# Will this change to a Trainium2 kernel pass its check?

The kernel runs 3 model parts in a row (mamba780, stable3, mt5d) on the 8 cores of one Trainium2 chip. It is written with Tile and Bass and kept as a source tree under src/, which a build step joins into one file. The check builds it, runs it in the instruction-level simulator with the race detector on, and compares the outputs with a reference. The source before the change passes.

## The change

~~~diff
--- a/src/common/stream.py
+++ b/src/common/stream.py
@@ -1,7 +1,7 @@
 from concourse import bass
 from src.common.types import BF, BYTES, P
 DEPTH = 12
-BETWEEN, BESIDE = 5, 2
+SHALLOW = 5
 PIECE = 170_000
 LONGEST = 2560
 def rows_by_block(src, width):
--- a/src/mamba780/outproj.py
+++ b/src/mamba780/outproj.py
@@ -38,9 +38,8 @@
         mine = w.x[:, bass.ds(core.pid * c.COLS, c.COLS)]
         nc.vector.scalar_tensor_tensor(y[:], ps[:], r[:], mine, op0=ALU.mult, op1=ALU.add)
         self.exchange.send(y[:])
+        nc.gpsimd.dma_start(out=core.outs[0][:, :], in_=y0[:, : c.D])
         return y0
     def repeat(self):
         self.core.nc.gpsimd.tensor_copy(self.y0[:, c.D :], self.y0[:, : c.TWICE])
-    def store(self):
-        self.core.nc.sync.dma_start(out=self.core.outs[0][:, :], in_=self.y0[:, : c.D], max_dma_last_dim=768)
 
--- a/src/mt5d/layer.py
+++ b/src/mt5d/layer.py
@@ -5,7 +5,7 @@
 from src.mt5d import config as c
 from src.mt5d.blocks import SLOTS
 def cross_half(core, w, x, keys, values, heads):
-    columns = norm.Columns(core, w, x, 1, 7, "t_hc")
+    columns = norm.Columns(core, w, x, 1, 7, "t_hc", BF)
     queries = attention.Queries(core, columns.gained, w.w["cq"], SLOTS, 1, "t_cqps")
     warm = Warmer(core, 0, "cross")
     warm.run(4, 128)
@@ -22,27 +22,21 @@
     mixed = attention.Attention(core, w, heads, c.MB, P, ((3, 5), 1, 7, 0), "t_ca").run(scores, value)
     weight = lambda j, m: w.w["co"][:, j * c.D + m * P : j * c.D + (m + 1) * P]
     return attention.add_projection(core, w, x, mixed, weight, SLOTS, 3, "t_x2")
-def mlp_half(core, w, x, far, stores):
+def mlp_half(core, w, x, far):
     t, n = w.acts.tile, CORES * c.HB * c.T
     every_h = t([P, CORES, c.KD * c.MINE], BF, name="t_everyh")
-    every_r = t([P, CORES, c.MINE], F32, name="t_everyr")
     every_x = t([P, CORES, c.KD * c.MINE], F32, name="t_everyx")
     hidden = t([P, n + c.PAD], BF, name="t_everyhid")
     core.nc.gpsimd.memset(hidden[:, n:], 0.0)
     rows = core.arena.over("t_wqkv", [c.T, CORES, c.COLS], BF, name="t_everyy")
     by_sender = hidden[:, :n].rearrange("p (r f) -> p r f", r=CORES)
-    exchange = Exchange(core, every_h[:], every_r[:], every_x[:], by_sender, far.buffer()[:], rows[:])
-    columns = norm.Columns(core, w, x, 2, 1, "t_hm")
-    exchange.send(columns.gained[:].rearrange("p j q -> p (j q)"))
-    exchange.send(columns.root()[:])
+    exchange = Exchange(core, every_h[:], every_x[:], by_sender, far.buffer()[:], rows[:])
+    exchange.send(norm.Columns(core, w, x, 2, 1, "t_hm").whole()[:].rearrange("p j q -> p (j q)"))
     exchange.send(x[:].rearrange("p j q -> p (j q)"))
-    core.stream.hold(every_h)
-    for store in stores:
-        store()
     far.part()
+    exchange.send(mlp.hidden(core, w, every_h)[:].rearrange("p m t -> p (m t)"))
+    residual = output.residual(core, w, every_x)
     far.part()
-    exchange.send(mlp.hidden(core, w, every_h, every_r)[:].rearrange("p m t -> p (m t)"))
-    residual = output.residual(core, w, every_x)
     exchange.send(far.own()[:])
     exchange.send(mlp.down(core, w, hidden, residual)[:])
     core.nc.sync.dma_start(out=core.outs[2][:, :], in_=rows[:].rearrange("t r f -> t (r f)"))
--- a/src/mt5d/mlp.py
+++ b/src/mt5d/mlp.py
@@ -1,7 +1,7 @@
 from src.common.matmul import chain
 from src.common.types import ACT, ALU, BF, CORES, F32, P
 from src.mt5d import config as c
-def hidden(core, w, every, root):
+def hidden(core, w, every):
     nc, t = core.nc, w.acts.tile
     parts = {}
     for bank, n in ((4, "gate"), (5, "up")):
@@ -9,14 +9,10 @@
         for m in range(c.HB):
             dst = ps[:, m, :].rearrange("p (r q) -> p r q", q=c.MINE)
             chain(nc, dst, [(w.w[n][:, j, m * P : (m + 1) * P], every[:, :, j * c.MINE : (j + 1) * c.MINE]) for j in range(c.KD)])
-    spread = root[:].rearrange("p r q -> p (r q)").unsqueeze(1).to_broadcast([P, c.HB, c.T])
-    scaled = {}
-    for n in ("gate", "up"):
-        scaled[n] = t([P, c.HB, c.T], F32, name="t_" + n)
-        nc.vector.tensor_tensor(scaled[n][:], parts[n][:], spread, op=ALU.mult)
-    nc.scalar.activation(scaled["gate"][:], scaled["gate"][:], ACT.Gelu_apprx_tanh)
+    act = t([P, c.HB, c.T], F32, name="t_act")
+    nc.scalar.activation(act[:], parts["gate"][:], ACT.Gelu_apprx_tanh)
     out = t([P, c.HB, c.T], BF, name="t_hid")
-    nc.vector.tensor_tensor(out[:], scaled["gate"][:], scaled["up"][:], op=ALU.mult)
+    nc.vector.tensor_tensor(out[:], act[:], parts["up"][:], op=ALU.mult)
     return out
 def down(core, w, every, residual):
     nc, t = core.nc, w.acts.tile
--- a/src/mt5d/norm.py
+++ b/src/mt5d/norm.py
@@ -19,10 +19,10 @@
     nc.vector.tensor_copy(x[:], raw[:, :, bass.ds(core.pid * c.MINE, c.MINE)])
     return h, r, x
 class Columns:
-    def __init__(self, core, w, x, i, bank, name):
+    def __init__(self, core, w, x, i, bank, name, dtype=F32):
         nc, t = core.nc, w.acts.tile
         self.core, self.w, self.bank, self.name = core, w, bank, name
-        self.gained, self.squares = t([P, c.KD, c.MINE], BF, name=name), t([P, c.KD, c.MINE], BF, name=name + "sq")
+        self.gained, self.squares = t([P, c.KD, c.MINE], dtype, name=name), t([P, c.KD, c.MINE], BF, name=name + "sq")
         gain = w.gains[:, i, :].unsqueeze(2).to_broadcast([P, c.KD, c.MINE])
         nc.vector.tensor_tensor(self.gained[:], x[:], gain, op=ALU.mult)
         nc.scalar.activation(self.squares[:], x[:], ACT.Square)
@@ -33,4 +33,9 @@
         r = self.w.acts.tile([P, c.MINE], F32, name=self.name + "r")
         norms.inv_root(core, r[:], ps[:], c.D, c.EPS)
         return r
+    def whole(self):
+        out, r = self.w.acts.tile([P, c.KD, c.MINE], BF, name=self.name + "n"), self.root()
+        spread = r[:].unsqueeze(1).to_broadcast([P, c.KD, c.MINE])
+        self.core.nc.vector.tensor_tensor(out[:], self.gained[:], spread, op=ALU.mult)
+        return out
 
--- a/src/schedule.py
+++ b/src/schedule.py
@@ -1,5 +1,5 @@
 from src.common.consts import Consts
-from src.common.stream import BESIDE, BETWEEN
+from src.common.stream import SHALLOW
 from src.common.warm import Warmer
 from src.handover import Handover
 from src.mamba780 import layer as mamba
@@ -81,7 +81,7 @@
     mix.pairs(0, 8, 4, cached)
     sc.chunk()
     cached.load_last()
-    stream.depth = BETWEEN
+    stream.depth = SHALLOW
     out.load_near()
     sm.row_parts(2, sc.out)
     mix.pairs(8, 8, 6, cached)
@@ -94,21 +94,10 @@
     mix.pairs(24, 8, 4, cached)
     t = mt5_plan.Weights(core, t_gains, handover.mem_side)
     t.load_memory()
-    stream.depth = BESIDE
     t.load_qkv()
     t.load_memory_weights()
-    stream.depth = BETWEEN
     t.load_o(0)
-    stream.depth = BESIDE
     t.load_o(1)
-    stream.depth = BETWEEN
-    t.load_cq()
-    stream.depth = BESIDE
-    t.load_co()
-    t.load_gate_up()
-    t.load_down()
-    for half in range(2):
-        out.load_far(half)
     mix.group_total(2)
     mix.begin(new, new_token.v)
     mix.fold(0, 24)
@@ -127,11 +116,20 @@
     memt = mt5_memory.transposed(core, t)
     m_out.repeat()
     far = oproj.Far(core, s, mixes, out, y0, x2)
+    stream.hold(x2)
+    t.load_cq()
     h, root, x0 = mt5_norm.first(core, t, x2)
     rows = handover.qkv(mt5_self.project(core, t, h, root))
     handover.source(mt5_memory.keys(core, t, memt), mt5_memory.values(core, t, memt))
+    stream.hold(handover.keys)
+    t.load_co()
+    out.load_far(0)
+    t.load_gate_up()
+    t.load_down()
+    out.load_far(1)
+    far.store_near()
     Warmer(core, 7, "qkv").run(6)
     xs = mt5_self.run(core, t, rows, x0, mask, h_self)
     xc = mt5.cross_half(core, t, xs, handover.keys, handover.values, h_cross)
-    mt5.mlp_half(core, t, xc, far, (m_out.store, far.store_near))
+    mt5.mlp_half(core, t, xc, far)
 
~~~

## Review

The change moves the streamed weight loads, drops the root exchange and moves two stores. This read asks how stream.py places the pieces, what depth and hold do, and which queue carries each load.

~~~text
$ cat -n src/common/stream.py | sed -n '1,61p'
1	from concourse import bass
2	from src.common.types import BF, BYTES, P
3	DEPTH = 12
4	BETWEEN, BESIDE = 5, 2
5	PIECE = 170_000
6	LONGEST = 2560
7	def rows_by_block(src, width):
8	    return src.rearrange("(j p) c -> p j c", p=width)
9	def columns(src, core, first, step, width):
10	    return src[:, bass.ds(core.sync_pid * step + first, width)]
11	def small(core, dst, src, engine="scalar"):
12	    return getattr(core.nc, engine).dma_start(out=dst, in_=src)
13	def pieces(dst, src):
14	    size = dst.shape[0] * BYTES[dst.dtype]
15	    for n in dst.shape[1:]:
16	        size *= n
17	    blocks = dst.shape[1] if len(dst.shape) > 2 else 1
18	    parts = min(blocks, -(-size // PIECE))
19	    if parts == 1:
20	        return [(dst, src)]
21	    rows = [slice(blocks * i // parts, blocks * (i + 1) // parts) for i in range(parts)]
22	    return [(dst[:, r, :], src[:, r, :]) for r in rows]
23	class Stream:
24	    def __init__(self, core):
25	        self.core = core
26	        self.sems = [core.tc.alloc_semaphore(f"stream{i}") for i in range(DEPTH)]
27	        self.next, self.depth = 0, DEPTH
28	    def load(self, tile, *loads):
29	        todo = [piece for dst, src in loads for piece in pieces(dst, src)]
30	        done, count = {}, {}
31	        for _ in todo:
32	            sem = self.sems[self.next % self.depth]
33	            self.next += 1
34	            count[sem.num] = count.get(sem.num, 0) + 16
35	            done[sem.num] = sem
36	        values = {(sem, count[num]): [tile] for num, sem in done.items()}
37	        sync, seen = self.core.nc.sync, {}
38	        with self.core.tc.tile_critical(done=values):
39	            first = self.next - len(todo)
40	            for i, (dst, src) in enumerate(todo):
41	                sem = self.sems[(first + i) % self.depth]
42	                if seen.get(sem.num):
43	                    sync.wait_ge(sem, seen[sem.num])
44	                seen[sem.num] = seen.get(sem.num, 0) + 16
45	                sync.dma_start(out=dst, in_=src, max_dma_last_dim=LONGEST).then_inc(sem, 16)
46	    def hold(self, tile):
47	        sync = self.core.nc.sync
48	        sync.keepalive_nop([sync.lower_ap(tile[:])])
49	class Pieces:
50	    def __init__(self, core, region, blocks, per_tile, cols, name):
51	        self.core, self.per_tile = core, per_tile
52	        self.tiles = [region.tile([P, per_tile, cols], BF, name=f"{name}{i}") for i in range(blocks // per_tile)]
53	    def load(self, src, first=0, last=None, beside=None):
54	        for i, tile in list(enumerate(self.tiles))[first:last]:
55	            rows = rows_by_block(src[i * self.per_tile * P : (i + 1) * self.per_tile * P, :], P)
56	            if beside:
57	                small(self.core, tile[:], rows, beside)
58	            else:
59	                self.core.stream.load(tile, (tile[:], rows))
60	    def block(self, k, first, last):
61	        return self.tiles[k // self.per_tile][:, k % self.per_tile, first:last]
~~~

stream.py 32 to 45 puts each piece on one of depth semaphores and on the sync queue. The diff touches the second half of src/schedule.py. This read asks in which order the old code issues the loads, the holds and the stores.

~~~text
$ cat -n src/schedule.py | sed -n '57,136p'
57	    qkv.project(h, folded, 1, range(6))
58	    turned = new_token.queries()
59	    qkv.project(h, folded, 1, range(6, 12))
60	    spread = scores.spread_queries(core, s, tab, turned, kt)
61	    new_token.keys_and_values()
62	    out = stable_plan.Output(core)
63	    sc, sm = scores.CacheScores(core, s, kt, spread), softmax.Softmax(core, s)
64	    mix = values.Mix(core, s, tab, sm.p)
65	    sc.chunk()
66	    sc.chunk()
67	    own = new_token.own_scores()
68	    sm.row_parts(0, sc.out)
69	    kt.pump(7, "avavava", kt.BESIDE)
70	    sm.row_maximum(0, own, 2)
71	    sc.chunk()
72	    sc.chunk()
73	    sm.exponents(0, sc.out, 2)
74	    sm.row_parts(1, sc.out)
75	    kt.pump(CHUNK, "vavav", kt.BESIDE)
76	    sm.row_maximum(1, own, 2)
77	    sc.chunk()
78	    sm.exponents(1, sc.out, 2)
79	    kt.pump(CHUNK, "vavav", kt.BESIDE)
80	    mix.group_total(0)
81	    mix.pairs(0, 8, 4, cached)
82	    sc.chunk()
83	    cached.load_last()
84	    stream.depth = BETWEEN
85	    out.load_near()
86	    sm.row_parts(2, sc.out)
87	    mix.pairs(8, 8, 6, cached)
88	    mix.group_total(1)
89	    sm.row_maximum(2, own, 2)
90	    handover = Handover(core, s)
91	    mix.pairs(16, 8, 3, cached)
92	    sm.exponents(2, sc.out, 2)
93	    new = sm.new_weights(own)
94	    mix.pairs(24, 8, 4, cached)
95	    t = mt5_plan.Weights(core, t_gains, handover.mem_side)
96	    t.load_memory()
97	    stream.depth = BESIDE
98	    t.load_qkv()
99	    t.load_memory_weights()
100	    stream.depth = BETWEEN
101	    t.load_o(0)
102	    stream.depth = BESIDE
103	    t.load_o(1)
104	    stream.depth = BETWEEN
105	    t.load_cq()
106	    stream.depth = BESIDE
107	    t.load_co()
108	    t.load_gate_up()
109	    t.load_down()
110	    for half in range(2):
111	        out.load_far(half)
112	    mix.group_total(2)
113	    mix.begin(new, new_token.v)
114	    mix.fold(0, 24)
115	    mix.pairs(32, 8, 6, cached)
116	    mix.fold(24, 40)
117	    mix.finish(0, 40)
118	    mix.pairs(40, 4, 3, cached)
119	    mix.fold(40, 44)
120	    mix.pairs(44, 4, 4, cached)
121	    mix.fold(44, 48)
122	    mixes = handover.mixes(mix.finish(40, 48))
123	    mask = mt5_self.causal(core, t)
124	    h_self, h_cross = Heads(core, t, PAIRS, "t_qself"), Heads(core, t, SLOTS, "t_qcross")
125	    Warmer(core, 7, "mixes").run(20)
126	    x2 = handover.near(out, y0)
127	    memt = mt5_memory.transposed(core, t)
128	    m_out.repeat()
129	    far = oproj.Far(core, s, mixes, out, y0, x2)
130	    h, root, x0 = mt5_norm.first(core, t, x2)
131	    rows = handover.qkv(mt5_self.project(core, t, h, root))
132	    handover.source(mt5_memory.keys(core, t, memt), mt5_memory.values(core, t, memt))
133	    Warmer(core, 7, "qkv").run(6)
134	    xs = mt5_self.run(core, t, rows, x0, mask, h_self)
135	    xc = mt5.cross_half(core, t, xs, handover.keys, handover.values, h_cross)
136	    mt5.mlp_half(core, t, xc, far, (m_out.store, far.store_near))
~~~

Open hazards: stream counts at depth 5, sync order against hold, offset reuse after moved loads, sends in new order. schedule.py 95 makes t from mt5_plan.Weights. This read asks where t's tiles lie.

~~~text
$ cat -n src/mt5d/plan.py | sed -n '1,57p'
1	from src.common import stream, vectors
2	from src.common.types import BF, CORES, F32, P
3	from src.mt5d import config as c
4	class Gains:
5	    def __init__(self, core):
6	        self.rows = core.consts.keep.tile([3 * c.KD, P], BF, name="t_rows")
7	        for i, n in enumerate(("g_a", "g_c", "g_m")):
8	            stream.small(core, self.rows[i * c.KD : (i + 1) * c.KD, :], vectors.rows_of(core.ins["mt5d_" + n]), "gpsimd")
9	    def columns(self, core):
10	        ps = vectors.columns(core, self.rows, 1, "t_rowps")
11	        outs = [core.consts.keep.tile([P, 3, c.KD], dtype, name=n) for dtype, n in ((BF, "t_gains"), (F32, "t_gains32"))]
12	        for out in outs:
13	            core.nc.vector.tensor_copy(out[:].rearrange("p i j -> p (i j)"), ps[:])
14	        return outs
15	class Weights:
16	    def __init__(self, core, gains, mem_side):
17	        self.core = core
18	        self.region, self.mem_side = core.arena.region("tw"), mem_side
19	        self.acts = core.arena.region("l3")
20	        self.w = {}
21	        self.gains, self.gains32 = gains
22	    def load_qkv(self):
23	        w = self.w["qkv"] = self.region.tile([P, 3, c.KD, c.COLS], BF, name="t_wqkv")
24	        parts = [(w[:, i, :, :], stream.rows_by_block(self._dram(n), P)) for i, n in enumerate("qkv")]
25	        self.core.stream.load(w, *parts)
26	    def load_memory(self):
27	        load = self.core.stream.load
28	        self.mem = self.region.tile([P, c.MB, c.D], BF, name="t_mem")
29	        load(self.mem, (self.mem[:], self.core.ins["mt5d_mem"].rearrange("(p m) d -> p m d", m=c.MB)))
30	    def load_memory_weights(self):
31	        load = self.core.stream.load
32	        for n in ("ck", "cv"):
33	            w = self.w[n] = self.region.tile([P, c.KD, c.SLOT], BF, name="t_w" + n)
34	            load(w, (w[:].rearrange("p j c -> p (j c)"), self._dram(n).rearrange("(p j) c -> p (j c)", p=P)))
35	    def load_o(self, half):
36	        if half == 0:
37	            self.o = stream.Pieces(self.core, self.region, c.KD, c.KD // 2, c.D, "t_wo")
38	        self.o.load(self._dram("o"), first=half, last=half + 1)
39	    def load_co(self):
40	        w = self.w["co"] = self.region.tile([c.SLOT, CORES * c.D], BF, name="t_wco")
41	        self.core.stream.load(w, (w[:].rearrange("p (j c) -> p j c", j=CORES), stream.rows_by_block(self._dram("co"), c.SLOT)))
42	    def load_cq(self):
43	        size = c.KD * c.D
44	        w = self.w["cq"] = self.region.tile([P, size + c.PAD], BF, name="t_wcq")
45	        self.core.nc.gpsimd.memset(w[:, size:], 0.0)
46	        self.core.stream.load(w, (w[:, :size].rearrange("p (j c) -> p j c", j=c.KD), stream.rows_by_block(self._dram("cq"), P)))
47	    def load_gate_up(self):
48	        load = self.core.stream.load
49	        for n in ("gate", "up"):
50	            w = self.w[n] = self.region.tile([P, c.KD, c.HID], BF, name="t_w" + n)
51	            load(w, (w[:], stream.rows_by_block(self._dram(n), P)))
52	    def load_down(self):
53	        load = self.core.stream.load
54	        w = self.w["down"] = self.region.tile([P, CORES * c.HB, c.COLS], BF, name="t_wdown")
55	        load(w, (w[:], stream.rows_by_block(self._dram("down"), P)))
56	    def _dram(self, n):
57	        return self.core.ins["mt5d_w_" + n][:, :]
~~~

plan.py 15 to 55 places the weights in region tw in call order and the activations in region l3; the order of the weight calls is the same in both versions. src/mamba780/outproj.py holds the moved store. This read asks where y0 lies.

~~~text
$ cat -n src/mamba780/outproj.py | sed -n '1,45p'
1	from concourse import bass
2	from src.common import norms
3	from src.common.exchange import BY_RECEIVER, Exchange
4	from src.common.matmul import chain
5	from src.common.types import ALU, AX, BF, CORES, F32, P
6	from src.mamba780 import config as c
7	from src.mamba780.mix import square_sums
8	PER_BANK = 2 * c.COLS
9	BLOCK = c.COLS + 2
10	class Output:
11	    def __init__(self, core, w):
12	        self.core, self.w = core, w
13	        self.every = w.acts.tile([P, CORES, BLOCK], BF, name="m_every")
14	        self.y0 = core.consts.keep.tile([P, c.D + c.TWICE], BF, name="y0")
15	        self.exchange = Exchange(core, self.every[:], self.y0[:, : c.D].rearrange("p (r f) -> p r f", r=CORES))
16	    def send(self, gained, squares):
17	        core, nc = self.core, self.core.nc
18	        own = self.w.acts.tile([P, CORES, BLOCK], BF, name="m_parts")
19	        for b in range(c.D // PER_BANK):
20	            ps = core.arena.bank(4 + b, [P, PER_BANK], name=f"m_yps{b}")
21	            cols = slice(b * PER_BANK, (b + 1) * PER_BANK)
22	            chain(nc, ps[:], [(gained[:, m, :], self.w.w_o[:, m, cols]) for m in range(c.VB)])
23	            if b == 1:
24	                sums = square_sums(core, self.w, squares)
25	                nc.vector.tensor_copy(own[:, :, c.COLS :], sums[:].unsqueeze(1).to_broadcast([P, CORES, 2]))
26	            src = ps[:].rearrange("p (s f) -> p s f", s=2)
27	            (nc.scalar.copy if b % 2 else nc.vector.tensor_copy)(own[:, 2 * b : 2 * b + 2, : c.COLS], src)
28	        self.exchange.send(own[:].rearrange("p s f -> p (s f)"), patterns=[BY_RECEIVER])
29	    def finish(self):
30	        core, w, every, y0 = self.core, self.w, self.every, self.y0
31	        nc, t = core.nc, w.acts.tile
32	        total, r = t([P, 1], F32, name="m_total"), t([P, 1], F32, name="m_r2")
33	        nc.vector.tensor_reduce(total[:], every[:, :, c.COLS :], axis=AX.XY, op=ALU.add)
34	        norms.inv_root(core, r[:], total[:], c.INNER, c.EPS)
35	        ps = core.arena.bank(1, [P, c.COLS], name="m_ysum")
36	        chain(nc, ps[:], [(core.consts.ident[:], every[:, k, : c.COLS]) for k in range(CORES)])
37	        y = t([P, c.COLS], BF, name="m_y")
38	        mine = w.x[:, bass.ds(core.pid * c.COLS, c.COLS)]
39	        nc.vector.scalar_tensor_tensor(y[:], ps[:], r[:], mine, op0=ALU.mult, op1=ALU.add)
40	        self.exchange.send(y[:])
41	        return y0
42	    def repeat(self):
43	        self.core.nc.gpsimd.tensor_copy(self.y0[:, c.D :], self.y0[:, : c.TWICE])
44	    def store(self):
45	        self.core.nc.sync.dma_start(out=self.core.outs[0][:, :], in_=self.y0[:, : c.D], max_dma_last_dim=768)
~~~

The second half of schedule.py is known; its first 56 lines are still unread. This read asks where m_out and y0 arise, and which loads and gpsimd work follow that point and so stand behind the store that the diff moves there.

~~~text
$ cat -n src/schedule.py | sed -n '1,57p'
1	from src.common.consts import Consts
2	from src.common.stream import BESIDE, BETWEEN
3	from src.common.warm import Warmer
4	from src.handover import Handover
5	from src.mamba780 import layer as mamba
6	from src.mamba780 import outproj as mamba_out
7	from src.mamba780 import plan as mamba_plan
8	from src.mt5d import layer as mt5
9	from src.mt5d import memory as mt5_memory
10	from src.mt5d import norm as mt5_norm
11	from src.mt5d import plan as mt5_plan
12	from src.mt5d import selfattn as mt5_self
13	from src.mt5d.blocks import PAIRS, SLOTS, Heads
14	from src.stable3 import fold, norm, oproj, qkv, scores, softmax, tables, values
15	from src.stable3 import keys as stable_keys
16	from src.stable3 import plan as stable_plan
17	CHUNK = 5
18	def run(core):
19	    nc, stream = core.nc, core.stream
20	    nc.scalar.preload_act_table_set(Consts.LN_EXP)
21	    m = mamba_plan.Weights(core)
22	    core.consts = Consts(core)
23	    core.pid = nc.partition_id()
24	    m_out = mamba_out.Output(core, m)
25	    s = stable_plan.Weights(core)
26	    kt = stable_keys.Transposer(core)
27	    s.load(0)
28	    kt.load(0)
29	    s.load(1)
30	    s.load(2)
31	    for i in range(1, 6):
32	        kt.load(i)
33	    s.load_small(core)
34	    t_gains = mt5_plan.Gains(core)
35	    folded = fold.Fold(core, s)
36	    m_out.send(*mamba.front(core, m, lambda: s.small_vectors(core)))
37	    folded.begin(m.acts)
38	    folded.diagonals(0, by_act=True)
39	    folded.tile(0)
40	    kt.pump(CHUNK, banks=(1, 2, 3, 7))
41	    t_gains = t_gains.columns(core)
42	    tab = tables.Tables(core, s)
43	    folded.diagonals(1, by_act=False)
44	    Warmer(core, 6, "parts").run(3)
45	    y0 = m_out.finish()
46	    folded.tile(1)
47	    folded.tile(2)
48	    folded.rows()
49	    cached = stable_plan.Values(core)
50	    xn = norm.normalized(core, s, y0)
51	    kt.pump(CHUNK, "aavav")
52	    h = norm.transposed(core, s, xn)
53	    folded.scale_singles()
54	    new_token = qkv.Turned(core, s, folded.ps)
55	    qkv.project(h, folded, 0, range(12))
56	    new_token.turn_queries()
57	    qkv.project(h, folded, 1, range(6))
~~~

schedule.py 45 returns y0 in region keep, and outproj.py 43 writes other columns than the moved store reads. schedule.py 90, 122, 126, 131 and 132 use Handover, and the new hold at schedule.py takes handover.keys. This read asks where src/handover.py places keys, the qkv rows and mixes, and which collective writes them.

~~~text
$ cat -n src/handover.py | sed -n '1,37p'
1	from src.common.exchange import Exchange
2	from src.common.types import BF, CORES, P
3	from src.mt5d import config as t
4	from src.stable3 import config as s
5	from src.stable3 import oproj
6	class Handover:
7	    def __init__(self, core, w):
8	        self.core, self.w = core, w
9	        keep = core.consts.keep
10	        self.size = CORES * s.HEADS * s.B
11	        self.every = w.late.tile([s.E, self.size + s.PAD], BF, name="s_every")
12	        core.nc.vector.memset(self.every[:, self.size :], 0.0)
13	        self.x2 = keep.tile([s.B, CORES, s.NEAR], BF, name="x2")
14	        self.t_qk = keep.tile([t.T, 2, CORES, t.COLS], BF, name="t_qk")
15	        self.t_v = keep.tile([t.T, CORES, t.COLS], BF, name="t_v")
16	        tm = self.mem_side = core.arena.region("tm")
17	        self.keys = tm.tile([t.SLOT, CORES, t.MEM], BF, name="t_ck")
18	        size = self.value_size = CORES * t.MB * t.SLOT
19	        self.values = tm.tile([P, size + t.PAD], BF, name="t_cv")
20	        core.nc.gpsimd.memset(self.values[:, size:], 0.0)
21	        values = self.values[:, :size].rearrange("p (r f) -> p r f", r=CORES)
22	        mixes = self.every[:, : self.size].rearrange("e (r f) -> e r f", r=CORES)
23	        self.exchange = Exchange(core, mixes, self.x2[:], self.t_qk[:], self.t_v[:], self.keys[:], values)
24	    def mixes(self, own):
25	        self.exchange.send(own[:].rearrange("e b n -> e (b n)"))
26	        return self.every
27	    def near(self, out, x):
28	        own = oproj.near(self.core, self.w, self.every, out, x)
29	        self.exchange.send(own[:])
30	        return self.x2
31	    def qkv(self, own):
32	        self.exchange.send(own[:, :2, :], patterns=["R p n f -> S p n R f"])
33	        self.exchange.send(own[:, 2, :], alone=True)
34	        return self.t_qk[:].rearrange("p n r f -> p n (r f)"), self.t_v[:].rearrange("p r f -> p (r f)")
35	    def source(self, keys, values):
36	        self.exchange.send(keys[:])
37	        self.exchange.send(values[:].rearrange("p m f -> p (m f)"))
~~~

handover.py 13 to 23 put keys and values in region tm and x2 in keep, with outputs sent in the order mixes, x2, t_qk, t_v, keys, values. Stream loads wait through tile_critical with done, at stream.py 38, and the change alters the number of semaphores in turn. This grep asks where docs describes tile_critical and done.

~~~text
$ grep -rnE 'tile_critical|keepalive_nop|done=' docs
(library or docs, not printed)
~~~

The grep pointed to the section on critical sections of docs/trainium-docs/programming-models/02-tile.md, lines 118 to 170, where counts in done start from the entry of the section. This read asks what happens when two sections share a semaphore and what a following section waits for.

~~~text
$ cat -n docs/trainium-docs/programming-models/02-tile.md | sed -n '116,172p'
(library or docs, not printed)
~~~

By 02-tile.md 157, the core's own increment on a semaphore listed in done= waits until the count of the previous section on it is complete, which closes the stream counts. Line 171 leaves it to the kernel to order a DMA on GpSimd that is still running when a REBASE comes. The moved store is a GpSimd DMA; whether a REBASE comes after it is open. This grep asks where REBASE is described.

~~~text
$ grep -rnE REBASE lib/concourse/tile.py
(library or docs, not printed)
~~~

The grep pointed to lib/concourse/tile.py, lines 656 to 665, in the docstring of TileCollectiveContext, and to line 1251, in its method rebase. This read asks what that context says of GpSimd DMAs that are not sends, and when the reset is issued.

~~~text
$ cat -n lib/concourse/tile.py | sed -n '610,688p'
(library or docs, not printed)
~~~

By tile.py 657 to 660, a REBASE comes from a call of rebase() or from Bacc: before the kernel's first send, before the opening send of every sending tc.If or tc.Switch arm or For_i iteration, and before the send that comes next after any of these; a tile_critical section with sends may contain one too. outproj.py 28 sends before the moved store. This grep asks whether src/ holds an arm or loop, who else uses removed names, and which tiles lie over others.

~~~text
$ grep -rnE '\.over\(|BETWEEN|BESIDE|\.store\(|t_act|arena\.place\(|For_i|tc\.If|Switch|rebase|add_manual_dep|gpsimd\.dma|Exchange\(|gather\(|"gpsimd"' src
src/stable3/values.py:14:        self.folded = core.arena.over("s_qspread", [P, c.PAIRS, parts, c.HEADS], BF, name="s_pv")
src/stable3/plan.py:40:            stream.small(core, self.rows[i * c.KD : (i + 1) * c.KD, :], rows_of(ins["stable3_" + n]), "gpsimd")
src/stable3/plan.py:43:            stream.small(core, self.angle_row[:, i * c.HALF : (i + 1) * c.HALF], ins["stable3_" + n][:, :], "gpsimd")
src/stable3/plan.py:61:            t = core.arena.place(self.at + (i + 1) * SLOT, [P, CHUNK, c.SLO * c.E], BF, f"s_kin{i}")
src/stable3/plan.py:67:        return self.core.arena.place(self.at + i * SLOT, [P, CHUNK // 2 * c.BLOCKS, P], BF, f"s_kt{i}")
src/stable3/keys.py:10:    BEFORE, BESIDE = (0, 1, 6, 7), (0, 1, 3, 4)
src/handover.py:23:        self.exchange = Exchange(core, mixes, self.x2[:], self.t_qk[:], self.t_v[:], self.keys[:], values)
src/mamba780/plan.py:40:            stream.small(core, dst, ins["mamba780_" + name].rearrange("(o h) -> o h", o=1), "gpsimd")
src/mamba780/outproj.py:15:        self.exchange = Exchange(core, self.every[:], self.y0[:, : c.D].rearrange("p (r f) -> p r f", r=CORES))
src/schedule.py:2:from src.common.stream import BESIDE, BETWEEN
src/schedule.py:69:    kt.pump(7, "avavava", kt.BESIDE)
src/schedule.py:75:    kt.pump(CHUNK, "vavav", kt.BESIDE)
src/schedule.py:79:    kt.pump(CHUNK, "vavav", kt.BESIDE)
src/schedule.py:84:    stream.depth = BETWEEN
src/schedule.py:97:    stream.depth = BESIDE
src/schedule.py:100:    stream.depth = BETWEEN
src/schedule.py:102:    stream.depth = BESIDE
src/schedule.py:104:    stream.depth = BETWEEN
src/schedule.py:106:    stream.depth = BESIDE
src/common/arena.py:32:        return self.arena.place(offset, shape, dtype, name)
src/common/stream.py:4:BETWEEN, BESIDE = 5, 2
src/common/exchange.py:24:def gather(core, dst, src, pattern=TO_ALL, stream=None):
src/common/exchange.py:25:    Exchange(core, dst, stream=stream).send(src, patterns=[pattern])
src/mt5d/output.py:6:    by_block = core.arena.over("t_wcq", [P, c.KD, CORES, c.MINE], F32, name="t_everyxj")
src/mt5d/layer.py:32:    rows = core.arena.over("t_wqkv", [c.T, CORES, c.COLS], BF, name="t_everyy")
src/mt5d/layer.py:34:    exchange = Exchange(core, every_h[:], every_r[:], every_x[:], by_sender, far.buffer()[:], rows[:])
src/mt5d/layer.py:49:    far.store()
src/mt5d/plan.py:8:            stream.small(core, self.rows[i * c.KD : (i + 1) * c.KD, :], vectors.rows_of(core.ins["mt5d_" + n]), "gpsimd")
~~~

The grep over src/ listed no For_i, If, Switch or rebase and no tile placed by over on t_wco, t_wgate, t_wup or t_wdown, so REBASE cannot follow the moved store from source arms. This grep asks which lines of mt5d read weights, to see whether any stands ahead of its moved load.

~~~text
$ grep -rnE 'w\.w\[|self\.w\[|w\.o\b|w\.mem\b|\.o\.block|class |def __init__' src/mt5d
src/mt5d/selfattn.py:22:    chain(nc, ps[:], [(h[:, j, :], w.w["qkv"][:, :, j, :]) for j in range(c.KD)])
src/mt5d/selfattn.py:39:    weight = lambda j, m: w.o.block(j, m * P, (m + 1) * P)
src/mt5d/norm.py:21:class Columns:
src/mt5d/norm.py:22:    def __init__(self, core, w, x, i, bank, name):
src/mt5d/layer.py:9:    queries = attention.Queries(core, columns.gained, w.w["cq"], SLOTS, 1, "t_cqps")
src/mt5d/layer.py:23:    weight = lambda j, m: w.w["co"][:, j * c.D + m * P : j * c.D + (m + 1) * P]
src/mt5d/mlp.py:11:            chain(nc, dst, [(w.w[n][:, j, m * P : (m + 1) * P], every[:, :, j * c.MINE : (j + 1) * c.MINE]) for j in range(c.KD)])
src/mt5d/mlp.py:24:    chain(nc, ps[:], [(every[:, k * c.T : k * c.T + P], w.w["down"][:, k, :]) for k in range(CORES * c.HB)])
src/mt5d/plan.py:4:class Gains:
src/mt5d/plan.py:5:    def __init__(self, core):
src/mt5d/plan.py:15:class Weights:
src/mt5d/plan.py:16:    def __init__(self, core, gains, mem_side):
src/mt5d/plan.py:23:        w = self.w["qkv"] = self.region.tile([P, 3, c.KD, c.COLS], BF, name="t_wqkv")
src/mt5d/plan.py:33:            w = self.w[n] = self.region.tile([P, c.KD, c.SLOT], BF, name="t_w" + n)
src/mt5d/plan.py:40:        w = self.w["co"] = self.region.tile([c.SLOT, CORES * c.D], BF, name="t_wco")
src/mt5d/plan.py:44:        w = self.w["cq"] = self.region.tile([P, size + c.PAD], BF, name="t_wcq")
src/mt5d/plan.py:50:            w = self.w[n] = self.region.tile([P, c.KD, c.HID], BF, name="t_w" + n)
src/mt5d/plan.py:54:        w = self.w["down"] = self.region.tile([P, CORES * c.HB, c.COLS], BF, name="t_wdown")
src/mt5d/memory.py:11:            transpose(core, ps[:, j, :], w.mem[:, m, j :: c.KD])
src/mt5d/memory.py:19:        chain(nc, ps[:], [(w.w["ck"][:, j, :], memt[:, j, cols]) for j in range(c.KD)])
src/mt5d/memory.py:26:        chain(nc, ps[:, m, :], [(memt[:, j, m * P : (m + 1) * P], w.w["cv"][:, j, :]) for j in range(c.KD)])
src/mt5d/attention.py:6:class Queries:
src/mt5d/attention.py:7:    def __init__(self, core, h, weight, blocks, bank, name):
src/mt5d/attention.py:18:class Attention:
src/mt5d/attention.py:19:    def __init__(self, core, w, heads, parts, size, banks, name):
src/mt5d/blocks.py:6:class Blocks:
src/mt5d/blocks.py:30:class Heads:
src/mt5d/blocks.py:31:    def __init__(self, core, w, blocks, name):
~~~

The last grep showed the readers of cq, co, gate, up and down at layer.py 9 and 23 and mlp.py 11 and 24, which cross_half and mlp_half run behind the moved loads. Collective slot reuse and GpSimd ring limits stay open and are weighed as small. Does the check on the changed kernel agree with a pass?

## Verdict

1. The change moves weight loads behind two holds, uses stream depth 5, sends the normalised h without its root, moves far.part, and stores y0 from GpSimd.
2. Stream counts: stream.py 42 to 45 waits before a semaphore repeats within a section, and by 02-tile.md 157 the core's own increment on a semaphore listed in done= waits until the previous section's count on it is complete. This closes the stream counts.
3. Holds: handover.keys needs the ck weights and t_mem (memory.py 11 and 19), which schedule.py 96 and 99 load earlier on sync; x2 needs the near weights, loaded at line 85. Readers of the moved mt5d weights (layer.py 9 and 23, mlp.py 11 and 24) follow the loads. No cycle shows.
4. Memory: the weight calls of plan.py keep their order among themselves; whether other tiles lie in tw is open.
5. Exchange: five outputs and five sends in matching order.
6. The weightiest risk is the GpSimd store of y0, whose order 02-tile.md 171 leaves to the kernel if a REBASE comes while it runs. outproj.py 28 sends earlier, and the grep showed no arm, loop or rebase. repeat writes other columns.
7. Values: multiplying by the root before the matmul is equivalent up to BF rounding. Open: collective slot reuse, GpSimd ring limits; both likely harmless.

Forecast: passes.

## The check

~~~text
tile_stack_mamba780_stable3_mt5d.py: 45 modules, 1784 lines
Relative error of output 0 in the simulator: 4.538e-03
Relative error of output 1 in the simulator: 5.551e-03
Relative error of output 2 in the simulator: 8.188e-03
1 passed
~~~

## What the pass rests on

The check agreed: it printed 1 passed with errors from 4.538e-03 to 8.188e-03 for three outputs. The moved y0 store rests on its place behind exchange.send in outproj.py and the acquire in exchange.py 21. This grep asks what the docs say of reading a shared output before its wait.

~~~text
$ grep -rnE 'shared_outs|acquire=|uninitialized|unwritten' docs/trainium-docs/programming-models/02-tile.md
(library or docs, not printed)
~~~

The grep in 02-tile.md for shared outputs is read together with the text on opening a collective in lib/concourse/tile.py, from line 2345. This read asks when shared outputs count as released and what an access between opening and wait does.

~~~text
$ cat -n lib/concourse/tile.py | sed -n '2345,2400p'
(library or docs, not printed)
~~~

By 02-tile.md 87, the signal with which other cores may write a tile has to name it: in its release=, for nc.gpsimd.remote_sem_update also in synchronizes=, or in shared_outs of tc.collective; the step of the opening barrier that carries the shared buffers is the first, on HBM pairs the second (tile.py 2353 to 2355). A read traced ahead of the wait then likely has no order against the arrivals. In outproj.py the store stands behind the send that declares that wait. Does the run fail if the two lines change places?

The moved store reads y0 on this core, and the exchange fills y0 with eight shares, one from each core. exchange.send calls cc.wait_inc with acquire of y0 (exchange.py 21), and later accesses wait for the arrivals. The store is ordered by standing behind that send. Traced ahead of it, the store meets no acquire, although the opening signal already lets peers write y0. The GpSimd DMA should then read y0 before its bytes have arrived and find them unwritten.

~~~diff
--- a/src/mamba780/outproj.py
+++ b/src/mamba780/outproj.py
@@ -37,8 +37,8 @@
         y = t([P, c.COLS], BF, name="m_y")
         mine = w.x[:, bass.ds(core.pid * c.COLS, c.COLS)]
         nc.vector.scalar_tensor_tensor(y[:], ps[:], r[:], mine, op0=ALU.mult, op1=ALU.add)
+        nc.gpsimd.dma_start(out=core.outs[0][:, :], in_=y0[:, : c.D])
         self.exchange.send(y[:])
-        nc.gpsimd.dma_start(out=core.outs[0][:, :], in_=y0[:, : c.D])
         return y0
     def repeat(self):
         self.core.nc.gpsimd.tensor_copy(self.y0[:, c.D :], self.y0[:, : c.TWICE])
~~~

A bad read: the simulator likely stops at the GpSimd DMA with a message on uninitialized bytes of y0; a data race between that read and the arriving sends is the second possibility.

~~~text
tile_stack_mamba780_stable3_mt5d.py: 45 modules, 1784 lines
E   concourse.bass_interp.WorkerFailure: Worker process crashed during simulation: 5 (exit code 1), 7 (exit code 1)
E   Worker 5 raised RuntimeError: Attempt to read data for sbuf tensor y0_217 (id: 29) accessed memory that's uninitialized [len(self.mem_ids) = 231]
E   caused by RuntimeError: in instruction I-984: OpDebugInfo(OpDebugInfoData { op_name: None, tensorizer_id: None, filename: Some("tile_stack_mamba780_stable3_mt5d.py"), lineno: Some(762), bass_funcname: Some("mamba780_outproj__Output.finish"), kernel_name: Some("test_tile_stack_mamba780_stable3_mt5d:timed_kernel"), 
E   (The other workers' errors are in this exception's `raised`, and on stderr.)
1 failed
~~~

## Why

In src/mamba780/outproj.py the changed kernel traces the GpSimd store of y0 behind self.exchange.send(y[:]). That send calls cc.wait_inc with y0 in acquire= (src/common/exchange.py, line 21), so the later read of y0 by the store waits for the arrivals. This kernel passed. With only these two lines exchanged, the run failed: workers 5 and 7 are named as crashed, and worker 5 stopped in Output.finish on a read of uninitialized y0 memory, which is no race detector's report. The runs do not isolate the other parts of the change, among them the moved weight loads, the stream depth, the two new holds, the moved far.part and the dropped root exchange.

In these runs, the store of y0 held where it was traced behind the send that acquires y0, and failed where it was traced ahead of it.

Read before the verdict: src/common/stream.py:1-61, src/schedule.py:57-136, src/mt5d/plan.py:1-57, src/mamba780/outproj.py:1-45, src/schedule.py:1-57, src/handover.py:1-37, docs/trainium-docs/programming-models/02-tile.md:116-172, lib/concourse/tile.py:610-688.
